# Will this change to a Trainium2 kernel pass its check?

The kernel runs 3 model parts in a row (pythia, gemma, granited) on the 8 cores of one Trainium2 chip. It is written with Tile and Bass and kept as a source tree under src/, which a build step joins into one file. The check builds it, runs it in the instruction-level simulator with the race detector on, and compares the outputs with a reference. The source before the change passes.

## The change

~~~diff
--- a/src/common/columns.py
+++ b/src/common/columns.py
@@ -59,7 +59,7 @@
         r, columns, c = self.region, self.region.columns, self.c
         L, nc = columns.L, columns.L.nc
         if self.late:
-            total = L.bank("summed", (P, c), n=(self.n + 1) % 8)[:]
+            total = L.bank("summed", (P, c), n=6 + self.n % 2)[:]
             add_on_pe(nc, total, [L.ident[:]] * CORES, self.got)
         else:
             scratch = L.small(f"scratch{self.n % 2}", [P, 4, columns.rooms[self.n % 2]], F32)[:, :, 0:c]
--- a/src/gemma/plan.py
+++ b/src/gemma/plan.py
@@ -56,9 +56,9 @@
     "part1": area(193, 4.5, "r1e", "r2e"),
     "o_mine": area(174.5, 2.25, "g_d0", "r2e"),
     "work": area(176.75, 3.5, "g_d0", "r2e"),
-    "rows1": area(20, 4.5, "r2c", "r2e"),
-    "rows2": area(142.25, 4.5, "r2c", "r2e"),
-    "rows3": area(188.5, 4.5, "r2c", "r2e"),
+    "rows1": area(43, 4.5, "r2a", "r2e"),
+    "rows2": area(161.5, 4.5, "r2a", "r2e"),
+    "rows3": area(188.5, 4.5, "r2a", "r2e"),
     "acc": banks(0, 4, "p_out", "g_last"),
     "turned": banks(4, 2, "p_out", "g_last"),
     "short": banks(6, 2, "p_out", "g_last"),
--- a/src/granited/plan.py
+++ b/src/granited/plan.py
@@ -4,7 +4,7 @@
 from src.granited.config import B
 AREAS = {
     "gathered0": area(166.25, 5, "r0b", "r2e"),
-    "gathered1": area(0, 4, "r2c", "r2e"),
+    "gathered1": area(142.25, 4, "r2a", "r2e"),
     "table32": area(76.25, 0.75, "g_mid", "r2e"),
     "consts": area(71, 5.25, "g_mid", "r2e"),
     "kt": area(180.25, 8.25, "g_d0", "r2a"),
@@ -31,7 +31,7 @@
     "r1e": {2: "v1 0 o0 4 o1 27 gu0 35"},
     "r2a": {2: "gu1 8"},
     "r2b": {2: "gu2 150.5"},
-    "r2c": {2: "gu3 115.5 d0 16 d1 31 d2 43 d3 161.5"},
+    "r2c": {2: "gu3 115.5 d0 16 d1 20 d2 0 d3 31"},
 }
 LAST_USE = {"kv": "a", "q": "a", "v": "b", "o": "c", "gu": "d", "d": "e"}
 def pages(stage):
--- a/src/granited/stage_decoder.py
+++ b/src/granited/stage_decoder.py
@@ -18,9 +18,9 @@
     "next0 next1 next2 next3 U60",
     "r1a L5 kv q score r1b W1 L3 O soft V60 turn mix r1c L2 tanh U61 G6 V61 M6 U70 U71 G7 out r1d L2 V70 V71 M7 U80 U81 G8 "
     "gate_up silu r1e L4 V80 V81 M8 D10 D11 X10 down send ahead next0 next1 next2 next3 D20 D21 X20 D30 D31 X30",
-    "r2a W1 L1 kv q score r2b W1 L1 soft D12 turn mix tanh D13 X11 D22 D23 X21 D32 D33 X31 r2c open1 W1 L5 out "
-    "D14 D15 X12 D24 D25 X22 D34 D35 X32 r2d gate_up silu D16 D17 X13 D26 D27 X23 D36 D37 X33 "
-    "r2e down last S1 N1 F1 S2 N2 F2 S3 N3 F3 stores_behind Y1 Y2 Y3",
+    "r2a open1 W1 L1 kv q score r2b W1 L1 soft D12 turn mix tanh D13 X11 D22 D23 X21 D32 D33 X31 r2c W1 L5 out "
+    "D14 D15 X12 D24 D25 X22 D34 D35 X32 D16 D17 X13 D26 D27 X23 r2d gate_up silu D36 D37 X33 S1 N1 F1 S2 N2 F2 "
+    "r2e down last S3 N3 F3 stores_behind Y1 Y2 Y3",
 )
 def begin(L, y):
     L.nc.scalar.preload_act_table_set(LN_EXP)
--- a/src/pythia/stage_out.py
+++ b/src/pythia/stage_out.py
@@ -6,8 +6,8 @@
 from src.pythia.config import D, HW, MIX_TILES, NT
 from src.pythia.plan import REGIONS, SPLIT
 SCRIPT = (
-    "m0 s0 m1 s1 r0 g0 gain m2 s2 r1 g1 early m3 half s3 r2 g2 m4 load s4 r3 g3 m5 load s5 r4 g4 m6 s6 r5 g5 m7 s7 r6 g6 m8 s8 m9 s9 "
-    "tx00 tx01 xe00 xe01 r7 g7 tx02 xe02 k0 r8 v0 r9 g9 qa0"
+    "m0 s0 m1 s1 r0 g0 gain m2 s2 r1 g1 early m3 half s3 r2 g2 m4 load s4 r3 g3 m5 load s5 r4 g4 m6 s6 r5 g5 m7 s7 m8 s8 m9 s9 r6 g6 "
+    "tx00 tx01 xe00 xe01 tx02 xe02 k0 v0 qa0 r7 g7 r8 r9 g9"
 )
 def load_residual(L):
     nc, ins = L.nc, L.ins
~~~

## Review

The diff moves the banks of the tile summed in src/common/columns.py, areas in both plans, the order of granited r2 and the pythia script. From the hunk in columns.py: which waits, banks and tiles does the region reduction use around line 62?

~~~text
$ cat -n src/common/columns.py | sed -n '1,80p'
1	from src.common.exchange import GATHER, SCATTER
2	from src.common.names import ALU, BF16, CORES, F32, P
3	from src.common.order import run_script
4	from src.common.sums import add_on_dve, add_on_pe
5	class Columns:
6	    def __init__(self, layer, window, plan, got, residual, output, late, by_all):
7	        self.L, self.window, self.got, self.residual, self.output = layer, window, got, residual, output
8	        widths = [c for _, _, split in plan for c in split]
9	        self.pitch = 2 * CORES * max(widths)
10	        self.rooms = [max(widths[n::2]) for n in range(2)]
11	        self.chunks = []
12	        for n, (i, f0, split) in enumerate(plan):
13	            region = Region(self, i, f0, sum(split) * CORES, n >= len(plan) - by_all)
14	            for k, c in enumerate(split):
15	                count = len(self.chunks)
16	                self.chunks.append(Chunk(region, count, sum(split[:k]), c, count >= len(widths) - late))
17	    @staticmethod
18	    def arrivals(plan):
19	        return sum(1 + len(split) for _, _, split in plan)
20	    def run(self, script, matmuls, others):
21	        run_script(script, {
22	            "m": lambda k: matmuls(self.chunks[k]),
23	            "s": lambda k: self.chunks[k].scatter(),
24	            "r": lambda k: self.chunks[k].reduce(),
25	            "g": lambda k: self.chunks[k].region.gather(),
26	            **others,
27	        })
28	class Region:
29	    def __init__(self, columns, i, f0, width, by_all):
30	        self.columns, self.i, self.f0, self.width, self.by_all = columns, i, f0, width, by_all
31	        self.c, self.slot = width // CORES, f0 // CORES
32	        self.got, self.every = columns.got[:, i, f0 : f0 + width], columns.output.tiles[i][:, f0 : f0 + width]
33	        self.mine = None
34	    def gather(self):
35	        columns, c = self.columns, self.c
36	        columns.window.gather(self.every.rearrange("p (r c) -> p r c", c=c), self.mine[:, 0:c], GATHER)
37	        where = slice(self.i * P, (self.i + 1) * P), slice(self.f0, self.f0 + self.width)
38	        columns.window.behind_arrival(columns.output.store(where, self.every, self.by_all))
39	class Chunk:
40	    def __init__(self, region, n, at, c, late):
41	        self.region, self.n, self.at, self.c, self.late = region, n, at, c, late
42	        self.width = c * CORES
43	        self.got = region.got[:, at * CORES : at * CORES + self.width].rearrange("p (r c) -> p r c", c=c)
44	    def of_weight(self, w, first, f, width):
45	        r = self.region
46	        f0 = r.f0 - first
47	        if self.c == r.c:
48	            return w[:, f0 + f : f0 + f + width]
49	        ranks = slice(f // self.c, (f + width) // self.c)
50	        return w[:, f0 : f0 + r.width].rearrange("p (r c) -> p r c", c=r.c)[:, ranks, self.at : self.at + self.c]
51	    def place_part(self):
52	        columns = self.region.columns
53	        self.part = columns.L.place("part", [P, self.width], BF16, self.n % 3 * columns.pitch)
54	        return self.part
55	    def scatter(self):
56	        src = self.part[:].rearrange("p (s c) -> p s c", c=self.c)
57	        self.region.columns.window.scatter(self.got, src, SCATTER)
58	    def reduce(self):
59	        r, columns, c = self.region, self.region.columns, self.c
60	        L, nc = columns.L, columns.L.nc
61	        if self.late:
62	            total = L.bank("summed", (P, c), n=(self.n + 1) % 8)[:]
63	            add_on_pe(nc, total, [L.ident[:]] * CORES, self.got)
64	        else:
65	            scratch = L.small(f"scratch{self.n % 2}", [P, 4, columns.rooms[self.n % 2]], F32)[:, :, 0:c]
66	            total, first = add_on_dve(nc, scratch, self.got)
67	            columns.window.behind_arrival(first)
68	        if r.mine is None:
69	            r.mine = L.small(f"mine{self.n % 3}", [P, columns.residual.shape[-1]], BF16)
70	        residual = columns.residual[:, r.i, r.slot + self.at : r.slot + self.at + c]
71	        nc.vector.tensor_tensor(out=r.mine[:, self.at : self.at + c], in0=total, in1=residual, op=ALU.add)
~~~

Chunk.reduce, lines 61 to 63, takes summed only for late chunks; place_part, line 53, reuses part by n modulo 3, and mine, line 69, by n modulo 3. From the hunk in src/pythia/stage_out.py: which chunks are late, and which banks do the matmuls and the entries k0, v0 and qa0 use?

~~~text
$ cat -n src/pythia/stage_out.py | sed -n '1,80p'
1	import concourse.bass as bass
2	from src.common.columns import Columns
3	from src.common.handover import Output
4	from src.common.names import ALU, BF16, CORES, F32, P
5	from src.common.pe import accumulate
6	from src.pythia.config import D, HW, MIX_TILES, NT
7	from src.pythia.plan import REGIONS, SPLIT
8	SCRIPT = (
9	    "m0 s0 m1 s1 r0 g0 gain m2 s2 r1 g1 early m3 half s3 r2 g2 m4 load s4 r3 g3 m5 load s5 r4 g4 m6 s6 r5 g5 m7 s7 r6 g6 m8 s8 m9 s9 "
10	    "tx00 tx01 xe00 xe01 r7 g7 tx02 xe02 k0 r8 v0 r9 g9 qa0"
11	)
12	def load_residual(L):
13	    nc, ins = L.nc, L.ins
14	    pid = L.program.rank_on("sync")
15	    x = ins["x"][:, :].rearrange("(t p) f -> p t f", p=P)
16	    xs = L.tile("xs", [P, NT, HW], BF16, "xs")
17	    bs = L.small("bs", [P, 2, HW], BF16)
18	    xbs = L.tile("xbs", [P, NT, HW], F32, "xbs")
19	    bias = L.small("bias_s", [P, HW], F32)
20	    for tiles in (slice(0, NT - 1), slice(NT - 1, NT)):
21	        for _, f0, split in [region for region in REGIONS if region[0] == tiles.start]:
22	            c, at = sum(split), f0 // CORES
23	            cols = bass.ds(pid * c + f0, c)
24	            L.stream.load(nc.sync, xs[:, tiles, at : at + c], x[:, tiles, cols])
25	            for n, name in enumerate(("b_o", "b_down")):
26	                L.stream.load(nc.sync, bs[:, n, at : at + c], ins[name][cols].partition_broadcast(P))
27	        nc.gpsimd.tensor_tensor(out=bias[:], in0=bs[:, 0, :], in1=bs[:, 1, :], op=ALU.add)
28	        for t in range(NT)[tiles]:
29	            nc.gpsimd.tensor_tensor(out=xbs[:, t, :], in0=xs[:, t, :], in1=bias[:], op=ALU.add)
30	def begin(L):
31	    L.y = Output.place(L, [f"y0{i}" for i in range(NT)], [P, D])
32	    L.open_window("out_window", *L.y.tiles)
33	    L.columns = Columns(L, L.out_window, REGIONS, L.got, L.xbs, L.y, late=3, by_all=2)
34	    L.next_bank = 2
35	def run(L, others):
36	    L.columns.run(SCRIPT, lambda chunk: chunk_matmuls(L, chunk), others)
37	def chunk_matmuls(L, chunk):
38	    r = chunk.region
39	    tok, half = slice(r.i * P, (r.i + 1) * P), r.f0 // SPLIT
40	    part, w_o, w_down = chunk.place_part(), L.w_o[half], L.w_down[half]
41	    w = max(w for w in range(1, 513) if chunk.width % w == 0)
42	    for f in range(0, chunk.width, w):
43	        ps = L.bank("summed", (P, w), n=L.next_bank % 8)
44	        L.next_bank += 1
45	        of = lambda rows: chunk.of_weight(rows, half * SPLIT, f, w)
46	        pairs = [(L.mixt[0 : r1 - r0, j, tok], of(w_o[0 : r1 - r0, j, :])) for j, (r0, r1) in enumerate(MIX_TILES)]
47	        pairs += [(hid[:, m_, tok], of(w_down[m])) for m, (hid, m_) in enumerate(L.hid)]
48	        accumulate(L.nc, ps[:], pairs)
49	        L.nc.scalar.copy(part[:, f : f + w], ps[:])
~~~

late=3 in line 33 of src/pythia/stage_out.py; matmuls walk the summed banks through next_bank modulo 8, starting at 2 (lines 34, 43). The homes of k0, v0 and qa0 are not shown there. From the import in line 7: what are REGIONS and the bank areas in src/pythia/plan.py?

~~~text
$ cat -n src/pythia/plan.py | sed -n '1,75p'
1	from src.common.arena import area, banks
2	from src.common.columns import Columns
3	from src.common.exchange import Spec
4	from src.common.names import P
5	from src.pythia.config import D, NT
6	AREAS = {
7	    "w_qkv": area(0, 37.5, "p_norm", "p_attn"),
8	    "ha": area(37.5, 20, "p_norm", "p_attn"),
9	    "w_up": area(57.5, 50, "p_norm", "p_up"),
10	    "hm": area(107.5, 20, "p_norm", "p_up"),
11	    "x": area(127.5, 20, "p_norm"),
12	    "xn": area(147.5, 10, "p_norm"),
13	    "qkv": area(157.5, 7.5, "p_norm", "p_up"),
14	    "rows": area(165, 7.5, "p_norm"),
15	    "prob": area(165, 8, "p_attn", "p_up"),
16	    "pt": area(173, 4, "p_attn", "p_up"),
17	    "qkt": area(177, 8, "p_norm", "p_up"),
18	    "mixt": area(185, 3, "p_attn", "p_outb"),
19	    "mix": area(188, 1.25, "p_attn", "p_up"),
20	    "tables": area(189.25, 3.75, "p_norm", "p_up"),
21	    "small": area(193, 13.75, "p_norm", "p_outb"),
22	    "w_down0": area(0, 25, "p_up", "p_out"),
23	    "w_o0": area(25, 7.5, "p_up", "p_out"),
24	    "w_down1": area(32.5, 25, "p_up", "p_outb"),
25	    "w_o1": area(127.5, 7.5, "p_up", "p_outb"),
26	    "hid": area(142.5, 10, "p_up", "p_outb"),
27	    "xbs": area(135, 5, "p_out", "p_outb"),
28	    "xs": area(140, 2.5, "p_out", "p_outb"),
29	    "got": area(57.5, 20, "p_out", "p_outb"),
30	    "part": area(174.5, 7.5, "p_out", "p_outb"),
31	    "warming": banks(7, 1, "p_norm"),
32	    "vectors": banks(0, 1, "p_norm"),
33	    "angles": banks(4, 1, "p_norm"),
34	    "biases": banks(6, 2, "p_norm"),
35	    "x_turned": banks(4, 3, "p_norm"),
36	    "proj": banks(0, 8, "p_norm", "p_attn"),
37	    "turned": banks(3, 1, "p_norm", "p_up"),
38	    "scores": banks(0, 8, "p_attn", "p_up"),
39	    "mixed": banks(0, 3, "p_attn", "p_up"),
40	    "up": banks(0, 2, "p_up"),
41	    "summed": banks(0, 8, "p_out", "p_outb"),
42	}
43	SCORES, MIXED = (0, 1, 4, 4), (0, 0, 2, 2)
44	SPLIT = D // 2
45	REGIONS = [(i, 0, (160,)) for i in range(NT)] + [(i, SPLIT, (160,)) for i in range(NT - 1)]
46	REGIONS += [(NT - 1, SPLIT, (96,)), (NT - 1, SPLIT + 768, (48, 16))]
47	WINDOWS = {"out_window": Spec({"got": ("got", [P, NT, D])}, Columns.arrivals(REGIONS))}
~~~

From the names in the script hunk: which lines of src define the entries k, v, qa, tx and xe that the changed script reorders, and which lines call Columns or take a bank?

~~~text
$ grep -rnE '"(k|v|qa|tx|xe|kt|early|half)": |Columns\(|bank\("|def bank|\(others|others=' src
src/pythia/norm.py:40:    c, tp = slice(i * P, (i + 1) * P), L.bank("x_turned", (P, 8, P), BF16, n)
src/pythia/stage_out.py:33:    L.columns = Columns(L, L.out_window, REGIONS, L.got, L.xbs, L.y, late=3, by_all=2)
src/pythia/stage_out.py:43:        ps = L.bank("summed", (P, w), n=L.next_bank % 8)
src/pythia/tables.py:24:    ps = L.bank("vectors", (P, KT, 4))
src/pythia/tables.py:32:        ps = L.bank("biases", (P, 3, HALF), n=1 - half)
src/pythia/tables.py:37:    ps = L.bank("angles", (P, RH, 9))
src/pythia/mlp.py:17:        ps = L.bank("up", n=m % 2)
src/pythia/mlp.py:23:    banks = [L.bank("up", n=n) for n in range(2)]
src/pythia/attention.py:7:    qkv, tq = L.qkv, L.bank("turned", (P, 8, P), BF16)
src/pythia/attention.py:14:    s = L.bank("scores", (P, NH, n if i < 2 else 512), n=SCORES[i])
src/pythia/attention.py:38:    tp = L.bank("turned", (P, 8, P), BF16)
src/pythia/attention.py:46:        L.t[f"o{i}"] = L.bank("mixed", (P, NH, HD), n=MIXED[i])
src/pythia/attention.py:61:    mix, tm = L.t[f"mix{i}"], L.bank("turned", (P, 3, P), BF16)
src/pythia/attention.py:67:    "q": qk_transpose, "s": scores, "r": row_max, "e": exponentials, "p": prob_transpose, "v": mix_values,
src/pythia/stage_norm.py:24:    bank = L.bank("warming")
src/pythia/qkv.py:4:def bank(L, at):
src/pythia/qkv.py:5:    return L.bank("proj", (P, HW), n=at)
src/schedule.py:39:        "early": gemma.build_early, "half": lambda: half(program, gemma), "load": lambda: gemma.loads.some(1),
src/schedule.py:42:    gemma_attention.run(gemma, {"early": lambda L: granited.load_early()})
src/gemma/stage_attention.py:9:    "sq": qkv.step_sq, "rs": qkv.step_rs, "rp": qkv.step_rp, "tx": qkv.step_tx, "xe": qkv.step_xe, "k": qkv.step_k,
src/gemma/stage_attention.py:10:    "v": qkv.step_v, "kve": qkv.step_kve, "kvx": qkv.step_kvx, "rk": qkv.step_rk, "qa": qkv.step_qa,
src/common/arena.py:20:def banks(start, count, first, last=None):
src/common/arena.py:71:    def bank(self, area, shape=(P, 512), dtype=F32, n=0):
src/common/columns.py:62:            total = L.bank("summed", (P, c), n=(self.n + 1) % 8)[:]
src/granited/plan.py:10:    "kt": area(180.25, 8.25, "g_d0", "r2a"),
src/granited/plan.py:36:LAST_USE = {"kv": "a", "q": "a", "v": "b", "o": "c", "gu": "d", "d": "e"}
src/granited/stage_decoder.py:53:            "w": lambda *digits: L.consts.warm_up(L.bank("warming"), int("".join(map(str, digits)))),
~~~

The ten chunks have summed banks 0 to 7 for their matmuls (plan.py lines 41, 45, 46). The script entries tx, xe, k, v, qa are bound in src/gemma/stage_attention.py to gemma steps in qkv (lines 9 and 10). From that grep: on which tiles and banks do these steps of src/gemma/qkv.py act?

~~~text
$ cat -n src/gemma/qkv.py | sed -n '1,75p'
1	from src.common.attention import rotate as turn
2	from src.common.names import ACTF, ALU, BF16, F32, P
3	from src.common.norms import inverse_root_pool, mean_plus_eps, square_sum
4	from src.common.pe import accumulate, transposes
5	from src.gemma.config import D, EPS, KD, TC
6	from src.gemma.tables import rotary
7	def step_sq(L, c):
8	    junk = L.scratch("junk", [P, D], BF16)
9	    square_sum(L.nc, junk[:], L.x.tiles[c][:, 0:D], L.ss_x[:, c : c + 1])
10	def step_rs(L, c):
11	    mean_plus_eps(L.nc, L.r_x[:, c : c + 1], L.ss_x[:, c : c + 1], D, EPS)
12	def step_rp(L, c):
13	    r = L.r_x[:, c : c + 1]
14	    inverse_root_pool(L.nc, r, r, L.consts.columns[-0.5][:])
15	def step_tx(L, c, g):
16	    tp = L.ps_x[c, g] = L.turned([P, 6, TC])
17	    x = L.x.tiles[c][:, 0:D].rearrange("t (p k) -> t k p", k=KD)
18	    transposes(L.nc, [(tp[:, i, :], x[:, 6 * g + i, :]) for i in range(6)], L.ident[:])
19	def step_xe(L, c, g):
20	    if c not in L.xT:
21	        L.xT[c] = L.place("xT", [P, KD, TC], BF16, bufs=3) if c else L.place("xT_first", [P, KD, TC], BF16)
22	    ks = slice(6 * g, 6 * g + 6)
23	    L.nc.vector.tensor_tensor(L.xT[c][:, ks, :], L.ps_x[c, g][:], L.gain_a[:, ks, :], ALU.mult)
24	def project(L, ps, c, w, first=0, end=KD):
25	    pairs = [(L.xT[c][:, k, :], w[k]) for k in range(first, end)]
26	    accumulate(L.nc, ps, pairs, start=(first == 0), stop=(end == KD))
27	def step_k(L, c):
28	    L.ps_kv[c] = L.acc([P, 2, P])
29	    project(L, L.ps_kv[c][:, 0, :], c, L.w_k)
30	def step_v(L, c):
31	    project(L, L.ps_kv[c][:, 1, :], c, L.w_v)
32	def step_kve(L, c):
33	    L.nc.scalar.activation(L.kv_mine[:, c], L.ps_kv[c][:], ACTF.Copy, scale=L.r_x[:, c : c + 1])
34	def step_kvx(L, c):
35	    halves = L.kv_all[:, c].rearrange("p h m f -> p h (m f)")
36	    L.pair.to_pair(halves, L.kv_mine[:, c].rearrange("p m f -> p (m f)"))
37	def rotate(L, c, who, multiply):
38	    by = []
39	    for i, tag in enumerate(("by_cos", "by_sin")):
40	        by.append(L.scratch(tag, [P, 2, P], F32))
41	        multiply(by[i][:], rotary(L, i, c).unsqueeze(1).to_broadcast([P, 2, P]))
42	    rot = L.rotated[who, c] = L.scratch("rotated", [P, 2, P], BF16)
43	    turn(L.nc, *([t[:, half] for half in range(2)] for t in (rot, *by)))
44	def step_rk(L, c):
45	    rotate(L, c, "k", lambda out, table: L.nc.vector.tensor_tensor(
46	        out, L.kv_all[:, c, :, 0, :], table, ALU.mult))
47	def step_qa(L, c):
48	    L.ps_q[c] = L.acc([P, 2, P])
49	    project(L, L.ps_q[c][:], c, L.w_q, end=KD // 2)
50	def step_q(L, c):
51	    project(L, L.ps_q[c][:], c, L.w_q, first=KD // 2)
52	def step_rq(L, c):
53	    rotate(L, c, "q", lambda out, table: L.nc.vector.scalar_tensor_tensor(
54	        out, L.ps_q[c][:], L.r_x[:, c : c + 1], table, ALU.mult, ALU.mult))
55	def transpose_rotated(L, c, who):
56	    tp = L.ps_rot[who, c] = L.turned([P, 2, TC])
57	    transposes(L.nc, [(tp[:, half, :], L.rotated[who, c][:, half, :]) for half in range(2)], L.ident[:])
58	def step_tk(L, c):
59	    transpose_rotated(L, c, "k")
60	def step_tq(L, c):
61	    transpose_rotated(L, c, "q")
62	def step_ke(L, c):
63	    L.nc.vector.tensor_copy(L.kT[:, :, c, :], L.ps_rot["k", c][:])
64	def step_qe(L, c):
65	    L.nc.scalar.copy(L.qT[:, :, c, :], L.ps_rot["q", c][:])
~~~

From the hunk of src/gemma/plan.py: which areas and banks stand beside rows1, rows2 and rows3, and which banks serve the projections that overlap p_outb?

~~~text
$ cat -n src/gemma/plan.py | sed -n '1,80p'
1	from src.common.arena import area, banks
2	from src.common.exchange import Spec
3	from src.common.names import CORES, P
4	from src.gemma.config import DS, NCH, TC
5	AREAS = {
6	    "w_k": area(97.5, 4.5, "p_out", "g_k"),
7	    "w_v": area(102, 4.5, "p_out", "g_k"),
8	    "w_q": area(106.5, 9, "p_out", "g_k"),
9	    "w_o": area(115.5, 9, "p_out", "g_mid"),
10	    "rotary": area(124.5, 2, "p_out", "g_mid"),
11	    "gain_row": area(152.5, 4.5, "p_out", "g_attn"),
12	    "gain_a": area(157, 4.5, "p_out", "g_k"),
13	    "kv_all": area(161.5, 4, "p_out", "g_o"),
14	    "mask": area(165.5, 0.75, "p_out", "g_o"),
15	    "tables": area(166.25, 3.25, "p_out", "g_last"),
16	    "x_rows": area(169.5, 2.25, "p_out", "g_last"),
17	    "sums": area(171.75, 2.75, "p_out", "r2e"),
18	    "w_gu0a": area(0, 9, "p_outb", "r0c"),
19	    "w_gu0b": area(9, 9, "p_outb", "r0c"),
20	    "w_gu0c": area(18, 9, "p_outb", "r0c"),
21	    "part_o": area(45, 9, "g_attn", "g_late"),
22	    "xT": area(57.5, 13.5, "g_attn", "g_k"),
23	    "qT": area(71, 2, "g_attn", "g_o"),
24	    "kT": area(73, 2, "g_attn", "g_o"),
25	    "kv_mine": area(75, 2, "g_attn", "g_o"),
26	    "h2T0": area(127.5, 4.5, "g_attn", "g_last"),
27	    "h2T": area(132, 13.5, "g_attn", "r1e"),
28	    "a_work": area(174.5, 14, "g_attn", "g_last"),
29	    "q_work": area(193, 4, "g_attn", "g_o"),
30	    "junk": area(147.5, 5, "g_attn", "g_j"),
31	    "xT_first": area(188.5, 4.5, "p_out", "g_attn"),
32	    "small": area(198.5, 8.25, "g_attn", "r2e"),
33	    "w_gu1a": area(77.5, 15, "g_j", "r0e"),
34	    "w_gu1b": area(92.5, 4.5, "g_k", "r0e"),
35	    "w_gu1c": area(97, 7.5, "g_o", "r0e"),
36	    "w_gu2a": area(57.5, 13.5, "g_o", "r1e"),
37	    "w_gu2b": area(104.5, 10.5, "g_o", "r1e"),
38	    "w_gu2c": area(147.5, 3, "g_o", "r1e"),
39	    "act0": area(145.5, 1, "g_mid", "g_last"),
40	    "act1": area(145.5, 1.5, "g_rows", "r1e"),
41	    "hid0": area(54.25, 2.25, "g_mid", "g_d3"),
42	    "hid1": area(47.5, 6.75, "g_rows", "r2e"),
43	    "w_down00": area(150.5, 10.25, "g_o", "g_d0"),
44	    "w_down01": area(115.5, 10.25, "g_late", "g_d1"),
45	    "w_down02": area(27, 10.25, "g_late", "g_d2"),
46	    "w_down03": area(37.25, 10.25, "g_last", "g_d3"),
47	    "w_down10": area(77.5, 10.25, "r1a", "r2e"),
48	    "w_down11": area(57.5, 10.25, "r2a", "r2e"),
49	    "w_down12": area(104.5, 10.25, "r2a", "r2e"),
50	    "w_down13": area(132, 10.25, "r2a", "r2e"),
51	    "recv0": area(188.5, 4.5, "g_last", "r0a"),
52	    "recv1": area(87.75, 4.5, "r1b", "r2e"),
53	    "recv2": area(92.25, 4.5, "r1b", "r2e"),
54	    "recv3": area(96.75, 4.5, "r1b", "r2e"),
55	    "part0": area(193, 4.5, "g_d0", "r0a"),
56	    "part1": area(193, 4.5, "r1e", "r2e"),
57	    "o_mine": area(174.5, 2.25, "g_d0", "r2e"),
58	    "work": area(176.75, 3.5, "g_d0", "r2e"),
59	    "rows1": area(20, 4.5, "r2c", "r2e"),
60	    "rows2": area(142.25, 4.5, "r2c", "r2e"),
61	    "rows3": area(188.5, 4.5, "r2c", "r2e"),
62	    "acc": banks(0, 4, "p_out", "g_last"),
63	    "turned": banks(4, 2, "p_out", "g_last"),
64	    "short": banks(6, 2, "p_out", "g_last"),
65	    "acc_beside": banks(0, 2, "g_d0", "r2e"),
66	    "turned_beside": banks(2, 1, "g_d0", "r2e"),
67	    "short_beside": banks(3, 1, "g_d0", "r2e"),
68	}
69	for c in range(NCH):
70	    AREAS[f"recv_o{c}"] = area(27 + 4.5 * c, 4.5, "g_attn", "g_mid" if c < NCH - 1 else "g_late")
71	GATE_UP = (
72	    ((0, 6, "w_gu0a"), (6, 12, "w_gu0b"), (12, 18, "w_gu0c")),
73	    ((0, 10, "w_gu1a"), (10, 13, "w_gu1b"), (13, 18, "w_gu1c")),
74	    ((0, 9, "w_gu2a"), (9, 16, "w_gu2b"), (16, 18, "w_gu2c")),
75	)
76	SCRATCH = {
77	    "junk": {"junk": 1}, "q_work": {"by_cos": 1, "by_sin": 1, "rotated": 4},
78	    "a_work": {
79	        "s": 2, "prob": 2, "probT": 2, "mix_mine": 2, "yg": 2, "junk_y": 1, "h2": 1, "h2_left": 1, "x1t": 3,
80	        "neg_max": 3, "sums": 3, "inv": 3, "st": 4, "su": 4, "r1": 4, "r2": 4,
~~~

From the hunk of src/granited/plan.py: which areas, pages and weights share the addresses of gathered1, d1, d2 and d3 in the stages r2a to r2e?

~~~text
$ cat -n src/granited/plan.py | sed -n '1,75p'
1	from src.common.arena import area, banks
2	from src.common.exchange import Spec
3	from src.common.names import CORES, P
4	from src.granited.config import B
5	AREAS = {
6	    "gathered0": area(166.25, 5, "r0b", "r2e"),
7	    "gathered1": area(0, 4, "r2c", "r2e"),
8	    "table32": area(76.25, 0.75, "g_mid", "r2e"),
9	    "consts": area(71, 5.25, "g_mid", "r2e"),
10	    "kt": area(180.25, 8.25, "g_d0", "r2a"),
11	    "small": area(123.5, 8.5, "r0a", "r2e"),
12	    "products": banks(4, 4, "g_d0", "r2e"),
13	    "keys": banks(4, 4, "g_d0", "r2e"),
14	    "warming": banks(0, 1, "r1a", "r2e"),
15	}
16	PAGES = {
17	    "g_d1": {0: "k0 150.5 k1 154.5"},
18	    "g_d2": {0: "kv 115.5 q0 119.5"},
19	    "g_d3": {0: "q1 27 v0 31"},
20	    "g_rows": {0: "v1 35 o0 39 o1 43"},
21	    "r0a": {0: "gu0 150.5"},
22	    "r0s": {0: "gu1 188.5"},
23	    "r0b": {0: "gu2 115.5 d0 161.5"},
24	    "r0c": {0: "gu3 27"},
25	    "r0d": {0: "d1 35 d2 39 d3 43", 1: "k0 0 k1 4 kv 8 q0 12 q1 16 v0 20"},
26	    "r0e": {1: "v1 150.5 o0 154.5 o1 115.5 gu0 188.5 gu1 27"},
27	    "r1a": {1: "gu2 0 gu3 35 d0 43 d1 161.5 d2 119.5"},
28	    "r1b": {1: "d3 8", 2: "k0 12 k1 16"},
29	    "r1c": {2: "kv 20 q0 150.5"},
30	    "r1d": {2: "q1 154.5 v0 115.5"},
31	    "r1e": {2: "v1 0 o0 4 o1 27 gu0 35"},
32	    "r2a": {2: "gu1 8"},
33	    "r2b": {2: "gu2 150.5"},
34	    "r2c": {2: "gu3 115.5 d0 16 d1 31 d2 43 d3 161.5"},
35	}
36	LAST_USE = {"kv": "a", "q": "a", "v": "b", "o": "c", "gu": "d", "d": "e"}
37	def pages(stage):
38	    for l, words in PAGES[stage].items():
39	        words = words.split()
40	        yield from ((l, key, float(at)) for key, at in zip(words[::2], words[1::2]))
41	for stage in PAGES:
42	    for l, key, at in pages(stage):
43	        tag = key.rstrip("0123456789")
44	        last = (f"r{l - 1}e" if l else "g_rows") if tag == "k" else f"r{l}{LAST_USE[tag]}"
45	        AREAS[f"{key}_{l}"] = area(at, 8 if tag == "gu" else 4, stage, last)
46	def gathered(n, names):
47	    for name in names.split():
48	        shape = [B, CORES, 256] if name == "last" else [P, CORES, 4 * B if name == "hid" else 2 * B]
49	        yield name, (f"gathered{n}", shape)
50	WINDOWS = {
51	    "gathers0": Spec(dict(gathered(0, "mix xm hid xa")), 11, counted=True),
52	    "gathers1": Spec(dict(gathered(1, "last")), 4, counted=True),
53	}
~~~

In src/gemma/qkv.py the steps k0 and qa0 take L.acc and tx takes L.turned, acc is banks 0 to 3 and turned banks 4 to 5 (src/gemma/plan.py lines 62, 63); summed moves to 6 or 7. Gathered1, rows1, rows2 and d1 to d3 also get new addresses, while rows3 stays at 188.5 and opens in r2a instead of r2c. Which lines of src define the windows, behind_arrival, gather, scatter, acc and turned?

~~~text
$ grep -rnE 'def (scatter|gather|behind_arrival|acc|turned|open_window|place|store|some|short|beside|warm_up|preload_ahead|run_script|tile|arrive)|behind_arrival\(|REGIONS|gathers1|rows\{|"rows|recv\{|class .*(Window|Stream|Output|Arena)|counted' src
src/main.py:13:def tile_stack_pythia_gemma_granited_kernel(tc, ins, outs):
src/pythia/stage_out.py:7:from src.pythia.plan import REGIONS, SPLIT
src/pythia/stage_out.py:21:        for _, f0, split in [region for region in REGIONS if region[0] == tiles.start]:
src/pythia/stage_out.py:33:    L.columns = Columns(L, L.out_window, REGIONS, L.got, L.xbs, L.y, late=3, by_all=2)
src/pythia/tables.py:14:    L.tile("rows", [P, D], BF16, "rows")
src/pythia/tables.py:15:    L.tile("rows2", [P, FC], BF16, "rows", 2 * D)
src/pythia/plan.py:14:    "rows": area(165, 7.5, "p_norm"),
src/pythia/plan.py:45:REGIONS = [(i, 0, (160,)) for i in range(NT)] + [(i, SPLIT, (160,)) for i in range(NT - 1)]
src/pythia/plan.py:46:REGIONS += [(NT - 1, SPLIT, (96,)), (NT - 1, SPLIT + 768, (48, 16))]
src/pythia/plan.py:47:WINDOWS = {"out_window": Spec({"got": ("got", [P, NT, D])}, Columns.arrivals(REGIONS))}
src/gemma/layer.py:19:    def acc(self, shape):
src/gemma/layer.py:21:    def turned(self, shape, dtype=BF16):
src/gemma/layer.py:23:    def short(self, shape):
src/gemma/plan.py:59:    "rows1": area(20, 4.5, "r2c", "r2e"),
src/gemma/plan.py:60:    "rows2": area(142.25, 4.5, "r2c", "r2e"),
src/gemma/plan.py:61:    "rows3": area(188.5, 4.5, "r2c", "r2e"),
src/gemma/plan.py:87:    }, arrivals=2 * NCH, counted=True),
src/gemma/plan.py:88:    "rows": Spec({
src/gemma/plan.py:92:    }, arrivals=3 * NCH, counted=True),
src/gemma/plan.py:93:    "end0": Spec({"recv0": ("recv0", [P, CORES, DS])}, 5, counted=True),
src/gemma/plan.py:94:    "end1": Spec({f"recv{c}": (f"recv{c}", [P, CORES, DS]) for c in range(1, NCH)}, 12, counted=True),
src/gemma/stage_attention.py:19:    "add_one_to_gains": add_one_to_gains, "take_x_rows": take_x_rows, "rows": lambda L: L.open_window("rows"),
src/gemma/stage_down.py:22:    L.layout.scatter(L.end1 if c else L.end0, L.t[f"recv{c}"][:, 2 * n : 2 * n + 2, :], part[:], ("part", number))
src/gemma/stage_down.py:26:    L.layout.add_parts(L.ps_y2[c], L.t[f"recv{c}"])
src/gemma/stage_down.py:41:    return L.t[f"rows{c}"] if c else L.y.tiles[0]
src/gemma/stage_down.py:47:def store(L, c):
src/gemma/stage_down.py:73:    def place(self):
src/gemma/stage_down.py:74:        return [self.L.tile(f"rows{c}", [P, CORES, DS], BF16, f"rows{c}") for c in range(1, NCH)]
src/common/handover.py:4:class Output:
src/common/handover.py:8:    def place(cls, layer, names, shape):
src/common/handover.py:10:    def store(self, where, in_, by_all=False, queue=None):
src/common/arena.py:22:class Arena:
src/common/arena.py:57:    def tile(self, owner, name, shape, dtype, at, bufs):
src/common/arena.py:68:    def place(self, area, shape, dtype, at=0, bufs=1):
src/common/arena.py:83:    def tile(self, name, shape, dtype, bufs=1, align=32):
src/common/stream.py:10:class Stream:
src/common/stream.py:69:    def some(self, n):
src/common/order.py:3:def run_script(script, table, *args, bulk=iter(()), nc=None):
src/common/rows.py:26:    def scatter(self, window, out, parts, key=None):
src/common/rows.py:32:    def gather(self, window, out, mine):
(73 lines in all)
~~~

From the hunk of src/granited/stage_decoder.py: what does open1 do, and in which order do W1, S, N, F, D and X stand, in the stages r2a to r2e?

~~~text
$ cat -n src/granited/stage_decoder.py | sed -n '1,80p'
1	from src.common.handover import Output
2	from src.common.names import BF16
3	from src.common.order import behind, run_script, see_all
4	from src.common.pe import copy_in_turn, transposes
5	from src.granited.attend import mix, scores, softmax, turn
6	from src.granited.config import B, LAYERS
7	from src.granited.mlp import down_proj, gate_up, gather_hid, out_proj
8	from src.granited.project import alloc_keys, prep_keys, project_kv, project_q
9	from src.granited.residual import Residual, first_x
10	LN_EXP, TANH = "natural_log_exp_and_others", "gelu_apprx_tanh_and_others"
11	INPUT = (
12	    "D00 D01 X00 g_d1 L2 D02 D03 X01 g_d2 L2 rope D04 D05 X02 g_d3 L2 D06 D07 X03 g_rows L3 keys0 keys1 keys2 keys3 "
13	    "r0a L1 U00 S0 U01 G0 N0 F0 P r0s L1 V00 V01 M0 U10 U11 G1 V10 V11 M1 U20 U21 G2 begin first Y0"
14	)
15	ORDERS = (
16	    "kv q score r0b open0 L2 soft V20 turn mix r0c L1 tanh V21 M2 U30 U31 G3 V30 input out "
17	    "r0d L9 V31 M3 U40 U41 G4 V40 V41 M4 gate_up silu r0e L5 U50 U51 G5 V50 V51 M5 down send ahead "
18	    "next0 next1 next2 next3 U60",
19	    "r1a L5 kv q score r1b W1 L3 O soft V60 turn mix r1c L2 tanh U61 G6 V61 M6 U70 U71 G7 out r1d L2 V70 V71 M7 U80 U81 G8 "
20	    "gate_up silu r1e L4 V80 V81 M8 D10 D11 X10 down send ahead next0 next1 next2 next3 D20 D21 X20 D30 D31 X30",
21	    "r2a W1 L1 kv q score r2b W1 L1 soft D12 turn mix tanh D13 X11 D22 D23 X21 D32 D33 X31 r2c open1 W1 L5 out "
22	    "D14 D15 X12 D24 D25 X22 D34 D35 X32 r2d gate_up silu D16 D17 X13 D26 D27 X23 D36 D37 X33 "
23	    "r2e down last S1 N1 F1 S2 N2 F2 S3 N3 F3 stores_behind Y1 Y2 Y3",
24	)
25	def begin(L, y):
26	    L.nc.scalar.preload_act_table_set(LN_EXP)
27	    L.tables.take_x(y)
28	    L.residual = Residual(L)
29	def wait_behind(L, engine, inst):
30	    behind(L.tc, engine.nop().ins, inst.ins, "leave the DMA engines to the gather")
31	def open_window(L, n, before):
32	    L.open_window(f"gathers{n}", *(before.place() if n else ()))
33	    if n:
34	        before.use(L.gathers1)
35	def out(L, l):
36	    L.x = L.residual.send("xm", out_proj(L, l))[:]
37	def send(L, l):
38	    L.x = L.residual.send("xa", L.y)[:]
39	def ahead(L):
40	    alloc_keys(L)
41	    L.nc.scalar.preload_act_table_set(LN_EXP)
42	def run(L, before):
43	    alloc_keys(L)
44	    for l, order in enumerate((INPUT + " " + ORDERS[0], *ORDERS[1:])):
45	        names = [f"r{l}{part}" for part in "abcde"] + "g_d1 g_d2 g_d3 g_rows r0s".split()
46	        stages = {name: (lambda stage: lambda: L.arena.enter(stage))(name) for name in names}
47	        run_script(order, {
48	            **stages, **before.words(), "L": lambda n: L.w.some(n),
49	            "loads_behind": lambda: wait_behind(L, L.nc.sync, L.arrived),
50	            "exchange_behind": lambda: wait_behind(L, L.nc.gpsimd, L.arrived),
51	            "stores_behind": lambda: wait_behind(L, L.nc.sync, L.nc.gpsimd.nop()),
52	            "begin": lambda: begin(L, before.y), "open": lambda n: open_window(L, n, before),
53	            "w": lambda *digits: L.consts.warm_up(L.bank("warming"), int("".join(map(str, digits)))),
54	            "keys": lambda n: prep_keys(L, l, n), "next": lambda n: prep_keys(L, l + 1, n),
55	            "rope": lambda: L.tables.rope(L.psum()), "first": lambda: first_x(L),
56	            "kv": lambda: project_kv(L, l), "q": lambda: project_q(L, l), "score": lambda: scores(L, l),
57	            "soft": lambda: softmax(L, l), "turn": lambda: turn(L, l), "mix": lambda: mix(L, l),
58	            "tanh": lambda: L.nc.scalar.preload_act_table_set(TANH), "input": lambda: L.residual.load(L.tables.x_own),
59	            "out": lambda: out(L, l), "gate_up": lambda: gate_up(L, l), "silu": lambda: gather_hid(L, l),
60	            "ahead": lambda: ahead(L), "down": lambda: down_proj(L, l), "send": lambda: send(L, l),
61	            "last": lambda: last(L, L.residual.last(L.y)),
62	        }, nc=L.nc)
63	    see_all(L.tc, L.nc.sync, [*L.stream.seen, *L.exchange.seen])
64	    y = Output(L, [L.t["last"]])
65	    y.store(slice(None), y.tiles[0][:].rearrange("b r n -> b (r n)"), by_all=True, queue=L.nc.scalar)
66	    L.exchange.settle()
67	def last(L, res):
68	    nc = L.nc
69	    o = L.small("osb", [B, 128, 2], BF16)
70	    for t in range(2):
71	        ps = L.ring("products", [B, 128], BF16)
72	        transposes(nc, [(ps[:], res[:, 32 * t : 32 * t + 32])], L.ident[:])
73	        copy_in_turn(nc, t + 1)(o[:, :, t], ps[:])
74	    L.gather("last", o[:].rearrange("b q t -> b (q t)"), "o")
~~~

Chunk and region sends go through a window with Spec (plan.py line 47), gathers1 is counted with 4 arrivals (src/granited/plan.py line 52), and open1 places the rows (stage_decoder.py lines 31 to 34). Definitions in the exchange file, imported in columns.py line 1, were not listed. How are increments and waits numbered there when sends change order?

~~~text
$ cat -n src/common/exchange.py | sed -n '1,80p'
1	from typing import NamedTuple
2	import concourse.bass as bass
3	from concourse.libnrt import PhysicalAddress, get_dma_mask_from_physical, logical_to_physical_core_id
4	from src.common.names import CORES, ENG, GROUP
5	from src.common.order import no_dep
6	GATHER = "R p f -> S p R f"
7	SCATTER = "R p S f -> S p R f"
8	RING = 64
9	IN_FLIGHT = 6
10	DMA_ENGINES = 16
11	class Spec(NamedTuple):
12	    buffers: dict
13	    arrivals: int
14	    counted: bool = False
15	    @property
16	    def slots(self):
17	        return self.arrivals + (IN_FLIGHT if self.counted else 0)
18	class Exchange:
19	    def __init__(self, tc):
20	        self.tc, self.nc = tc, tc.nc
21	        self.sent = []
22	        self.seen = []
23	        self.windows = 0
24	    def open(self, name, buffers, slots, counted=False):
25	        self.windows += 1
26	        return Window(self, name, buffers, slots, counted)
27	    def settle(self, left=0):
28	        while len(self.sent) > left:
29	            self.wait_sent(0)
30	    def settle_key(self, key):
31	        for i in reversed(range(len(self.sent))):
32	            if self.sent[i][4] == key:
33	                self.wait_sent(i)
34	    def wait_sent(self, i):
35	        window, slot, n, source, _ = self.sent.pop(i)
36	        window.cc.wait_inc(slot, n, acquire_for_writing=[source], block_collective=True)
37	        window.free_sent.append(slot)
38	class Window:
39	    def __init__(self, exchange, name, buffers, slots, counted):
40	        self.exchange, self.counted = exchange, counted
41	        every = [b[:] for b in buffers]
42	        sems = RING if exchange.windows == 1 else slots
43	        with exchange.tc.collective(replica_groups=GROUP, sems=sems, shared_outs=every, stream=name) as cc:
44	            cc.wait_entry_barrier(synchronizes=every)
45	        self.cc, self.free, self.free_sent = cc, list(cc.sems)[-slots:], []
46	    def slot(self):
47	        return self.free.pop(0)
48	    def sent_slot(self):
49	        if not self.counted:
50	            return None
51	        self.exchange.settle(IN_FLIGHT - 1)
52	        return self.free_sent.pop() if self.free_sent else self.slot()
53	    def gather(self, out, in_, pattern, key=None, **sizes):
54	        self._broadcast("repeat", out, in_, pattern, key, sizes)
55	    def scatter(self, out, in_, pattern, key=None, **sizes):
56	        self._broadcast("rearrange", out, in_, pattern, key, sizes)
57	    def _broadcast(self, form, out, in_, pattern, key, sizes):
58	        sent, recv = self.sent_slot(), self.slot()
59	        inc = self.cc.remote_dma_broadcast_einops(
60	            out, in_, remote_sem=recv, local_sem=sent, sizes=sizes or None, **{form: pattern}
61	        )
62	        self.exchange.seen.append(self.cc.wait_inc(recv, inc, acquire=[out]).ins)
63	        if self.counted:
64	            n = self.exchange.nc.gpsimd.remote_dma_broadcast_local_sem_inc
65	            self.exchange.sent.append((self, sent, n, in_, key))
66	        else:
67	            self.exchange.seen.append(self.cc.last_trigger.ins)
68	    def send(self, moves_of, engines, out, source, arrivals, key=None):
69	        sent, recv = self.sent_slot(), self.slot()
70	        ends = set()
71	        for arm in self.exchange.tc.SwitchCoreId([ENG.Pool], n=128):
72	            rank = arm.logical % CORES
73	            moves = moves_of(rank)
74	            self.cc.remote_dma_fused(transfers_to(arm, moves, recv.sem, engines), local_sem=sent)
75	            ends.add(len(moves) * engines)
76	            if arrivals(rank):
77	                self.cc.wait_inc(recv, arrivals(rank), acquire=[out])
78	        (end,) = ends
79	        self.exchange.sent.append((self, sent, end, source, key))
80	    def to_pair(self, halves, mine):
~~~

src/common/exchange.py answers: each broadcast takes a recv slot of its own (lines 47, 58), and line 62 calls wait_inc for it with acquire=[out]. Uncounted windows pass no local_sem (lines 49, 50). How do the libraries guard the source of such a broadcast?

~~~text
$ grep -rnE 'local_sem is None|local_sem is not None|not local_sem|without local_sem|local_sem=None|local_sem:.*None|source.*(remote|collective|broadcast)|implicit.*(release|local)|reuse.*(source|in_)|def last_trigger|def wait_entry_barrier' lib/concourse
(library or docs, not printed)
~~~

The grep in lib/concourse showed local_sem defaulting to none in the collective methods of tile.py and passed on as none; no guard of the source was shown. From the overwrite of part by m9: what does tile.py record for the source there? The stage_down.py steps behind S, N and F stay unread.

~~~text
$ cat -n lib/concourse/tile.py | sed -n '1143,1222p'
(library or docs, not printed)
~~~

tile.py lines 1143 to 1222 did not show how the source of a broadcast without local_sem is guarded. That hazard and the unread stage_down.py steps stay open. Does the changed kernel pass?

## Verdict

1. The late totals of chunks 7, 8, 9 (columns.py 16, stage_out.py 33) move from summed banks 0, 1, 2 to 7, 6, 7. k0, v0 and qa0 now precede r7; they use acc, banks 0 to 3, and tx uses turned, banks 4 and 5 (gemma/plan.py 62, 63). Banks 6 and 7 lie outside both.
2. m9 rewrites part slot 0 (columns.py 53) before r6 g6. Uncounted sends pass no local_sem (exchange.py 49, 50). Sends s7 and s8, each with a wait_inc for its arrivals (line 62), lie between. What ties the copy to them was not read: open.
3. gathered1 at 142.25 to 146.25, rows1 at 43 to 47.5 and rows2 at 161.5 to 166 open in r2a. h2T, act1, d0_1 and d1_1 there end in r1e. rows3 at 188.5 follows gu0_1, which ends in r1d; kt ends at 188.5.
4. d1 at 20 follows kv_2, last in r2a; d2 at 0 follows v1_2, last in r2b; d3 at 31 to 35 lies between o1_2 and gu0_2. These meet no live area in the two plans.
5. F1 and F2 now precede last. Each send takes its own recv slot in script order (exchange.py 47, 58), so counts likely do not mix; the bodies of S, N and F were not read: open.
6. Step 2 weighs most; it likely comes out clean, so the kernel likely passes.

Forecast: passes.

## The check

~~~text
tile_stack_pythia_gemma_granited.py: 50 modules, 2494 lines
Relative error of output 0 in the simulator: 3.907e-03
Relative error of output 1 in the simulator: 6.517e-03
Relative error of output 2 in the simulator: 7.707e-03
1 passed
~~~

## What the pass rests on

The run passed with relative errors of at most 7.707e-03, which does not show why. The bank choice in line 62 of src/common/columns.py keeps the late totals off acc, where k0, v0 and qa0 now write earlier. In src/common/arena.py, where bank is defined at line 71: how are the tiles of two areas over one bank made?

~~~text
$ cat -n src/common/arena.py | sed -n '20,95p'
20	def banks(start, count, first, last=None):
21	    return Area(start * BANK, count * BANK, first, last or first, banks=True)
22	class Arena:
23	    def __init__(self, tc, stages, plans):
24	        self.tc, self.order = tc, {stage: n for n, stage in enumerate(stages)}
25	        self.areas = {(owner, name): a for owner, plan in plans.items() for name, a in plan.items()}
26	        self.now, self.stage = 0, stages[0]
27	        self.check()
28	    def check(self):
29	        for who, a in self.areas.items():
30	            assert a.start + a.size <= (PSUM_BYTES if a.banks else SBUF_BYTES), f"area {who} ends too high"
31	        sbuf = {who: a for who, a in self.areas.items() if not a.banks}
32	        for (x, a), (y, b) in combinations(sbuf.items(), 2):
33	            together = self.order[a.first] <= self.order[b.last] and self.order[b.first] <= self.order[a.last]
34	            assert not (together and a.meets(b)), (
35	                f"areas {x} and {y} are live together and share bytes; free then: "
36	                + str(self.free(max(a.first, b.first, key=self.order.get)))
37	            )
38	    def free(self, stage):
39	        n, at, gaps = self.order[stage], 0, []
40	        live = [a for a in self.areas.values() if not a.banks and self.order[a.first] <= n <= self.order[a.last]]
41	        for a in sorted(live) + [Area(SBUF_BYTES, 0, stage, stage)]:
42	            if a.start > at:
43	                gaps.append((at / KB, (a.start - at) / KB))
44	            at = max(at, a.start + a.size)
45	        return gaps
46	    def __enter__(self):
47	        self._sb = self.tc.tile_pool(name="arena", bufs=1)
48	        self._ps = self.tc.tile_pool(name="banks", bufs=1, space=bass.MemoryType.PSUM)
49	        self.sb, self.ps = self._sb.__enter__(), self._ps.__enter__()
50	        return self
51	    def __exit__(self, *args):
52	        self._ps.__exit__(*args)
53	        self._sb.__exit__(*args)
54	    def enter(self, stage):
55	        assert self.order[stage] >= self.now, stage
56	        self.now, self.stage = self.order[stage], stage
57	    def tile(self, owner, name, shape, dtype, at, bufs):
58	        a = self.areas[owner, name]
59	        assert self.order[a.first] <= self.now <= self.order[a.last], f"{owner}'s area {name} is not live"
60	        slot = -(-size_of(shape, dtype) // BANK) * BANK if a.banks else size_of(shape, dtype)
61	        assert at + bufs * slot <= a.size, f"{owner}'s area {name} is too small"
62	        place = f"{owner}_{name}_{at}"
63	        pool = self.ps if a.banks else self.sb
64	        return pool.tile(list(shape), dtype, name=place, tag=place, bufs=bufs, offset=a.start + at)
65	class Places:
66	    def __init__(self, arena, owner):
67	        self.arena, self.owner, self.shelves = arena, owner, {}
68	    def place(self, area, shape, dtype, at=0, bufs=1):
69	        assert at % 32 == 0, (area, at)
70	        return self.arena.tile(self.owner, area, shape, dtype, at, bufs)
71	    def bank(self, area, shape=(P, 512), dtype=F32, n=0):
72	        return self.arena.tile(self.owner, area, shape, dtype, n * BANK, 1)
73	    def ring(self, area, shape, dtype=F32):
74	        return self.arena.tile(self.owner, area, shape, dtype, 0, self.arena.areas[self.owner, area].size // BANK)
75	    def shelf(self, area):
76	        if area not in self.shelves:
77	            self.shelves[area] = Shelf(self, area)
78	        return self.shelves[area]
79	class Shelf:
80	    def __init__(self, places, area):
81	        self.places, self.area, self.end, self.names = places, area, 0, {}
82	        self.start = places.arena.areas[places.owner, area].start
83	    def tile(self, name, shape, dtype, bufs=1, align=32):
84	        if name not in self.names:
85	            at = -(-(self.start + self.end) // align) * align - self.start
86	            room = -(-size_of(shape, dtype) // 32) * 32
87	            self.names[name], self.end = (at, room, bufs), at + room * bufs
88	        at, room, count = self.names[name]
89	        assert size_of(shape, dtype) <= room and bufs == count, f"{name} had {room} bytes, {count} times"
90	        return self.places.place(self.area, shape, dtype, at, bufs)
~~~

From the grep line for acc at line 19 of src/gemma/layer.py: which banks does L.acc take, for k0 and qa0?

~~~text
$ cat -n src/gemma/layer.py | sed -n '8,45p'
8	    def __init__(self, program):
9	        super().__init__(program, "gemma", WINDOWS)
10	        self.rotary, self.beside = [], ""
11	        for name in (
12	            "xT ps_x ps_kv ps_q rotated ps_rot ps_s s neg_max sums prob ps_p probT ps_o mix_mine ps_y "
13	            "part_o ps_sum yg st_mine total r1 r2 h2 h2_left ps_h ps_left x1t x1t_ready ps_u act w_gu w_down part ps_y2 y2"
14	        ).split():
15	            setattr(self, name, {})
16	    def scratch(self, tag, shape, dtype):
17	        ((area, bufs),) = ((area, tags[tag]) for area, tags in SCRATCH.items() if tag in tags)
18	        return self.shelf(area).tile(tag, shape, dtype, bufs)
19	    def acc(self, shape):
20	        return self.ring("acc" + self.beside, shape, F32)
21	    def turned(self, shape, dtype=BF16):
22	        return self.ring("turned" + self.beside, shape, dtype)
23	    def short(self, shape):
24	        return self.ring("short" + self.beside, shape, F32)
25	    def load_early(self):
26	        self.loads = self.stream.follow("gemma", all_loads(self))
27	        self.loads.until("gains")
28	    def build_early(self):
29	        self.open_window("pair")
30	        build_mask(self)
31	        self.layout = RowLayout(self.nc, self.shelf("sums"), self.shelf("tables"), self.ident)
~~~

From L.ps_kv and L.ps_q in src/gemma/qkv.py lines 28 and 48: in what order do the scripts of src/gemma/stage_attention.py consume chunk 0 through kve, q and rq after the pythia script?

~~~text
$ grep -rnE 'kve|rq|qa|"k0|sq0|enter|run_script' src/gemma/stage_attention.py
2:from src.common.order import run_script
10:    "v": qkv.step_v, "kve": qkv.step_kve, "kvx": qkv.step_kvx, "rk": qkv.step_rk, "qa": qkv.step_qa,
11:    "q": qkv.step_q, "rq": qkv.step_rq, "tk": qkv.step_tk, "tq": qkv.step_tq, "ke": qkv.step_ke, "qe": qkv.step_qe,
22:sq0 rs0 rp0 kve0 kvx0 tx10 sq1 tx11 xe10 xe11 tx12 rs1
23:xe12 rp1 k1 q0 v1 rq0 qa1 kve1 rk0 kvx1 take_x_rows rows sq2 tx20 tx21 xe20 tx22 enter_j q1 xe22 xe21 tq0 tk0 qe0 qa2 ke0
24:rq1 s0 k2 th0 mm0 ex0 tx30 sq3 v2 pn0 rs2 xe30 rp2 tp0 tx31 q2 xe31 pe0 rs3 rk1 kve2 a0 tx32
26:od06 o07 th1 od04 k3 oc07 mm1 px01 enter_k ex1 v3 pn1 rq2 qa3 kve3 kvx3 add_one_to_gains rk2 tq2 tp1 q3 pe1 qe2 tk2 a1
27:ke2 rq3 me1 enter_o s2 o10 th2 o11 ap0 oc11 mm2 od10 ex2 tq3 o12 o13 ya0 od12 qe3 pn2 ts0 oc13 yg0 o14
31:o35 od30 yc1 od32 tz1 px30 enter_mid w0 load_third rc1 rd1 h1 g0 oc35 th21 u0 he1 hx1 gm0 o36 od36 ap2 ya2 ts2 o37 ra2
32:w1 rb2 oc37 od34 yg2 px31 x12 yc2 tz2 enter_late g1 u1 rc2 rd2 h2 gm1 w2 th22 g2 he2 hx2 u2 gm2 w3 g3 u3 gm3
33:w4 g4 ap3 enter_last ya3 u4 gm4 ts3 ra3 yg3 rb3 x13 w5 g5 yc3 tz3 u5 gm5 rc3 rd3 h3 w6 g6 th23 he3 hx3 open_end u6 gm6
36:def enter_j(L):
38:    L.arena.enter("g_j")
40:def enter_k(L):
41:    L.arena.enter("g_k")
43:def enter_o(L):
44:    L.arena.enter("g_o")
52:def enter_mid(L):
53:    L.arena.enter("g_mid")
55:def enter_late(L):
56:    L.arena.enter("g_late")
59:def enter_last(L):
62:    L.arena.enter("g_last")
65:    "warm": lambda L, n: L.consts.warm_up(L.acc([P, 512]), n), "enter_j": enter_j, "enter_k": enter_k, "enter_o": enter_o, "enter_mid": enter_mid, "load_third": load_third, "enter_late": enter_late,
66:    "enter_last": enter_last,
71:    return {name: step(TABLE[name]) for name in ("tx", "xe", "k", "v", "qa")}
77:    run_script(STEPS, {**TABLE, **others, "open_end": open_first}, L, nc=L.nc)
~~~

The scripts show kve0 in the first printed line of attention steps and q0 in the next, and acc is a ring of four banks taken at fixed offsets (arena.py lines 64, 74), with bank overlap unchecked at line 31. The tiles of k0 and qa0 are therefore live while r7, r8 and r9 run. What does the check say when only the bank choice goes back?

Line 62 of src/common/columns.py puts the late totals in banks 6 and 7. It keeps them off acc, a ring over banks 0 to 3 in which k0 with v0, and qa0, now take tiles before r7. Those tiles are still needed by kve0 and q0 in the later attention script. With the old choice the totals of chunks 7, 8 and 9 take banks 0, 1 and 2, and any two acc slots meet one of these. A total should then wait for a release that comes only with a later use, so Tile's scheduler should find a deadlock at the build.

~~~diff
--- a/src/common/columns.py
+++ b/src/common/columns.py
@@ -59,7 +59,7 @@
         r, columns, c = self.region, self.region.columns, self.c
         L, nc = columns.L, columns.L.nc
         if self.late:
-            total = L.bank("summed", (P, c), n=6 + self.n % 2)[:]
+            total = L.bank("summed", (P, c), n=(self.n + 1) % 8)[:]
             add_on_pe(nc, total, [L.ident[:]] * CORES, self.got)
         else:
             scratch = L.small(f"scratch{self.n % 2}", [P, 4, columns.rooms[self.n % 2]], F32)[:, :, 0:c]
~~~

The build should fail with a deadlock of Tile's scheduler: the tile summed of a late chunk, in bank 0, 1 or 2, likely waits for a slot while an acc tile, whose last use comes later, is live on its bytes.

~~~text
tile_stack_pythia_gemma_granited.py: 50 modules, 2494 lines
E   concourse.bass_interp.DeadlockException: Deadlock detected!
E   Tile pythia_summed_0_2195 (needed by I-2196, InstMatmult from src/common/pe.py:8) is waiting for a slot of tag 'pythia_summed_0' (without tag= or offset=, a tile's tag is its name) of pool 'banks' (bufs=1); live tiles on the bytes of that tag's free slots: gemma_acc_0_2148.
E   If tiles on the same bytes must be live at the same time, give one of them other bytes, for example with offset= or a larger ring window.
Core 0 deadlocked waiting for tile slot pythia_summed_0_2195 (space=PSUM, bytes=262144, tag=Some("pythia_summed_0_banks_98")) in I-2196
(cores stuck: [0]; every core's waits and its program are in check.log)
1 failed
~~~

## Why

The changed pythia script runs k0, v0 and qa0 before r7, so gemma's acc tiles, in banks 0 to 3, are taken before the late totals. Line 62 of src/common/columns.py puts the totals of chunks 7, 8 and 9 in summed banks 7, 6 and 7. With only that line put back, Tile's scheduler reported a deadlock at the build: pythia_summed_0_2195 waited for a slot while gemma_acc_0_2148 was live on its bytes. The runs do not isolate what protects part when m9 precedes r6, nor the new areas and order of granited's r2 stages. In these runs a late total on the bytes of a live acc tile failed at the build, while late totals in banks free of live acc tiles went with a pass.

Read before the verdict: src/common/columns.py:1-80, src/pythia/stage_out.py:1-80, src/pythia/plan.py:1-75, src/gemma/qkv.py:1-75, src/gemma/plan.py:1-80, src/granited/plan.py:1-75, src/granited/stage_decoder.py:1-80, src/common/exchange.py:1-80, lib/concourse/tile.py:1143-1222.
